# Will this change to a Trainium2 kernel pass its check?

The kernel runs 3 model parts in a row (stable3, qwenmoe, mobilellm) on the 8 cores of one Trainium2 chip. It is written with Tile and Bass and kept as a source tree under src/, which a build step joins into one file. The check builds it, runs it in the instruction-level simulator with the race detector on, and compares the outputs with a reference. The source before the change passes.

## The change

~~~diff
--- a/src/common/exchange.py
+++ b/src/common/exchange.py
@@ -23,16 +23,16 @@
         return self
     def broadcast(self, dst, src, **pattern):
         return self.cc.remote_dma_broadcast_einops(dst, src, remote_sem=self.came, **pattern)
-    def expect(self, count):
-        self.cc.wait_inc(self.came, count, acquire=[t[:] for t in self.tensors])
+    def expect(self, count, hold=False):
+        self.cc.wait_inc(self.came, count, acquire=[t[:] for t in self.tensors], block_collective=hold)
     def rows_to_owners(self, dst, src):
         n = 0
         for half in range(2):
             rows = slice(48 * half, 48 * half + 48)
             n += self.broadcast(dst[rows, :], src[rows, :], rearrange="R (S t) n -> S (R t) n", sizes={"t": 6})
         self.expect(n)
-    def features_to_owners(self, dst, src, width):
-        self.expect(self.broadcast(dst[:], src[0:48, 0:CORES * width], rearrange="R q (S n) -> S q R n", sizes={"n": width}))
+    def features_to_owners(self, dst, src, width, hold=False):
+        self.expect(self.broadcast(dst[:], src[0:48, 0:CORES * width], rearrange="R q (S n) -> S q R n", sizes={"n": width}), hold)
     def sequences_to_owners(self, dst, src):
         self.expect(self.broadcast(dst[:].bitcast(F32), src[:].bitcast(F32), rearrange="R (S t) n -> S (R t) n", sizes={"t": 6}))
     def slots_to_all(self, dst, src):
--- a/src/mobilellm/mlp.py
+++ b/src/mobilellm/mlp.py
@@ -13,7 +13,7 @@
     rstd = pool.inc(nc.gpsimd.tensor_tensor(out=st[:48, 51:52], in0=st[:48, 50:51], in1=mem["minus_half"][:48, 0:1], op=ALU.pow))
     pool.wait(nc.vector, rstd)
     return dve.inc(nc.vector.tensor_scalar(out=mem["rdiag"][:], in0=kit.c32["ident"][:48, 0:48], scalar1=st[:48, 51:52], scalar2=None, op0=ALU.mult))
-def run(kit):
+def run(kit, upto):
     nc, mem, stream = kit.nc, kit.mem, kit.stream
     pe, act, dve, freed = (kit.lines[n] for n in ("pe", "act", "dve", "freed"))
     r3 = mem["r4"][:].rearrange("p (o t) -> p o t", o=1).broadcast_to([128, HID, 48])
@@ -26,6 +26,8 @@
                     h = mem["h4a"][:, k, :] if k < 8 else mem["h4b"][:]
                     mm = nc.tensor.matmul(mem.bank[b][:, 48 * m:48 * m + 48], lhsT=w[:, k, 128 * m:128 * m + 128], rhs=h,
                                           start=k == 0, stop=k == TILES - 1)
+                    if m == k == 0 and name == "gate":
+                        stream.issue(upto, hold=(pe, pe.inc(mm)))
             stream.free(mm, f"mo_{name}")
             if name == "gate":
                 dve.wait(nc.tensor, diag)
--- a/src/qwenmoe/config.py
+++ b/src/qwenmoe/config.py
@@ -24,8 +24,7 @@
     for e in range(EXPERTS):
         w = matrix(ins, "down", e)
         main, tail = w[0:256].rearrange("(k p) n -> p k n", p=128), w[256:352]
-        halves = [slice(0, 1024), slice(1024, 2048)]
-        out.append(Load(f"qw_down{e}0", [128, 2, D], lambda t, main=main: [(t[..., c], main[..., c]) for c in halves]))
-        out.append(Load(f"qw_down{e}1", [96, 1, D], lambda t, tail=tail: [(t[:, 0, c], tail[:, c]) for c in halves]))
+        out.append(Load(f"qw_down{e}0", [128, 2, D], lambda t, main=main: [(t[:], main)]))
+        out.append(Load(f"qw_down{e}1", [96, 1, D], lambda t, tail=tail: [(t[:, 0, :], tail)]))
     return out
 
--- a/src/schedule.py
+++ b/src/schedule.py
@@ -16,9 +16,9 @@
 from src.stable3 import rest as stable3_rest
 def loads(ins):
     return (stable3_config.loads(ins) + qwenmoe_config.loads_in(ins) + qwenmoe_config.loads_down(ins)
-            + mobilellm_config.loads_project(ins) + mobilellm_config.loads_mlp(ins) + mobilellm_config.loads_past(ins, "k")
-            + mobilellm_config.loads_past(ins, "v") + stable3_rest.loads(ins) + mobilellm_config.loads_out(ins))
-LATE = ["mo_gate", "mo_up", "mo_down"]
+            + mobilellm_config.loads_project(ins) + mobilellm_config.loads_past(ins, "k") + mobilellm_config.loads_past(ins, "v")
+            + stable3_rest.loads(ins) + mobilellm_config.loads_out(ins) + mobilellm_config.loads_mlp(ins))
+LATE = []
 def run(tc, ins, outs):
     kit = Kit(tc, ins, outs)
     mem = kit.mem = Arena(kit.nc)
@@ -30,27 +30,27 @@
         second_layer(kit, mem, x)
         third_layer(kit, mem, x)
 def first_layer(kit, mem, x):
-    stable3.run(kit, "qw_up11")
+    stable3.run(kit, "qw_gate21")
     x.at("y0 parts").rows_to_owners(mem["got1"], mem["part1"])
 def second_layer(kit, mem, x):
     vectors.spread(kit)
     head.run(kit)
     x.at("h2").slots_to_all(mem["ht2"], mem["h2t"])
-    qwenmoe.run(kit, "mo_down")
-    x.at("y1 parts").features_to_owners(mem["gotf"], mem["part2"], MINE)
+    qwenmoe.run(kit, "mo_k")
+    x.at("y1 parts").features_to_owners(mem["gotf"], mem["part2"], MINE, hold=True)
+    x.at("y1 row parts").rows_to_owners(mem["got2"], mem["part2"])
 def third_layer(kit, mem, x):
     nc, outs = kit.nc, kit.outs
-    project.run(kit, "mo_k")
+    project.run(kit, "mo_v")
     x.at("qkv parts").sequences_to_owners(mem["gq"], mem["pq"])
     keys.run(kit)
-    attend.run(kit, "mo_o")
-    x.at("y1 row parts").rows_to_owners(mem["got2"], mem["part2"])
+    attend.run(kit, "mo_up")
     x.at("mix").slots_to_all(mem["mt_all"], mem["mt"])
     outputs.rows(kit, "y1", "got2", 4, 5)
     stable3_rest.run(kit)
     out.run(kit)
     x.at("h4").mine_to_all(mem["h4a"], mem["h4b"], mem["pay"], mem["ss_row"], mem["ss_all"])
-    mlp.run(kit)
+    mlp.run(kit, "mo_down")
     x.at("rest parts").rows_to_owners(mem["got_o"], mem["part_o"])
     x.at("rows").to_rank0(row_pieces(mem["out0"], mem["y0"], 4, 512) + row_pieces(mem["out1"], mem["y1"], 4, 512))
     nc.sync.dma_start(out=outs[0][:, 0:2048], in_=mem["out0"][:])
--- a/src/stable3/config.py
+++ b/src/stable3/config.py
@@ -18,7 +18,7 @@
     wd = ins["stable3_w_down"]
     for d in range(3):
         src = wd[256 * d:256 * d + 256, 0:MAIN].rearrange("(k p) n -> p k n", p=128)
-        out.append(Load(f"st_down{d}", [128, PER_LOAD, MAIN], lambda t, src=src: [(t[..., a:a + 1024], src[..., a:a + 1024]) for a in (0, 1024)]))
-    out.append(Load("st_down3", [96, 1, MAIN], lambda t: [(t[:, 0, a:a + 1024], wd[768:864, a:a + 1024]) for a in (0, 1024)]))
+        out.append(Load(f"st_down{d}", [128, PER_LOAD, MAIN], lambda t, src=src: [(t[:], src)]))
+    out.append(Load("st_down3", [96, 1, MAIN], lambda t: [(t[:, 0, :], wd[768:864, 0:MAIN])]))
     return out
 
~~~

## Review

The change moves loads in src/schedule.py, adds hold to expect and moves an issue into src/mobilellm/mlp.py. Which files make up src/, and where do the stream and the exchange lie?

~~~text
$ wc -l src/*
    1 src/NAME
  206 src/build.py
   57 src/common/arena.py
   33 src/common/consts.py
   61 src/common/exchange.py
   12 src/common/kit.py
   30 src/common/lines.py
   12 src/common/outputs.py
   26 src/common/shards.py
   77 src/common/stream.py
   59 src/common/vectors.py
    3 src/common/warm.py
    6 src/main.py
  131 src/mobilellm/attend.py
   37 src/mobilellm/config.py
   17 src/mobilellm/finish.py
   37 src/mobilellm/keys.py
   65 src/mobilellm/mlp.py
   35 src/mobilellm/out.py
   60 src/mobilellm/project.py
   30 src/qwenmoe/config.py
   34 src/qwenmoe/down.py
   51 src/qwenmoe/experts.py
   50 src/qwenmoe/head.py
   26 src/qwenmoe/layer.py
   64 src/schedule.py
   23 src/stable3/config.py
   31 src/stable3/down.py
   44 src/stable3/gate_up.py
   35 src/stable3/layer.py
   59 src/stable3/norm.py
   23 src/stable3/rest.py
 1435 total
~~~

The list gave 32 files, among them src/common/stream.py with 77 lines and src/common/exchange.py with 61. How does the stream place a load in memory, on which queue and semaphore, and what do issue, hold and free do?

~~~text
$ cat -n src/common/stream.py | sed -n '1,77p'
1	from dataclasses import dataclass, field
2	from src.common.arena import RING, size_of
3	from src.common.kit import BF16
4	from src.common.lines import Line
5	SEMS = 16
6	@dataclass
7	class Load:
8	    name: str
9	    shape: list
10	    pieces: object
11	    tensor: object = None
12	    ready: int = 0
13	    line: object = None
14	    rank: int = 0
15	    after: int = -1
16	    dmas: list = field(default_factory=list)
17	class Stream:
18	    def __init__(self, kit, loads, late):
19	        self.kit, self.loads, self.issued, self.released = kit, loads, 0, 0
20	        self.by_name = {ld.name: ld for ld in loads}
21	        self.order = [ld for ld in loads if ld.name not in late] + [self.by_name[n] for n in late]
22	        for i, ld in enumerate(self.order):
23	            ld.rank = i
24	        self.lines = [Line(kit.tc, f"load{i}") for i in range(SEMS)]
25	        for line in self.lines:
26	            kit.lines[line.name] = line
27	        self.freed = kit.lines["freed"] = Line(kit.tc, "freed")
28	        self.plan()
29	    def plan(self):
30	        at, spans, counts = 0, [], [0] * SEMS
31	        for i, ld in enumerate(self.loads):
32	            n = size_of(ld.shape, BF16)
33	            if at + n > RING:
34	                at = 0
35	            ld.tensor = self.kit.mem.put(f"w{i}", ld.shape, BF16, self.kit.mem.ring_at + at)
36	            over = [self.loads[k].rank for k, (a, b) in enumerate(spans) if a < at + n and at < b]
37	            if i >= SEMS:
38	                over.append(self.loads[i - SEMS].rank)
39	            ld.after = max(over, default=-1)
40	            spans.append((at, at + n))
41	            at += n
42	            ld.line, ld.dmas = self.lines[i % SEMS], ld.pieces(ld.tensor)
43	            counts[i % SEMS] += 16 * len(ld.dmas)
44	            ld.ready = counts[i % SEMS]
45	        for i in range(1, len(self.loads)):
46	            self.loads[i].after = max(self.loads[i].after, self.loads[i - 1].after)
47	    def issue(self, upto, hold=None):
48	        sync = self.kit.nc.sync
49	        if hold:
50	            hold[0].wait(sync, hold[1])
51	        last = self.loads.index(self.by_name[upto])
52	        while self.issued <= last:
53	            ld = self.loads[self.issued]
54	            if ld.after >= 0:
55	                self.freed.wait(sync, ld.after + 1)
56	            for dst, src in ld.dmas:
57	                count = ld.line.inc(sync.dma_start(out=dst, in_=src), 16)
58	            assert count == ld.ready
59	            self.issued += 1
60	    def wait(self, engine, name):
61	        ld = self.by_name[name]
62	        ld.line.wait(engine, ld.ready)
63	        return ld.tensor
64	    def free(self, inst, name):
65	        assert self.order[self.released].name == name, (name, self.order[self.released].name)
66	        self.released += 1
67	        self.freed.inc(inst)
68	    def count_of(self, name):
69	        return self.by_name[name].rank + 1
70	    def begin(self):
71	        self.first = self.released, self.issued
72	    def ends(self, sec):
73	        for i in range(self.first[0], self.released):
74	            sec.ends(self.freed, i + 1, self.order[i].tensor)
75	        for ld in self.loads[self.first[1]:self.issued]:
76	            if ld.rank >= self.released:
77	                sec.ends(ld.line, ld.ready, ld.tensor)
~~~

The list placed the exchange in src/common/exchange.py with 61 lines. Which semaphore do the broadcasts use, and which tensors does each expect acquire?

~~~text
$ cat -n src/common/exchange.py | sed -n '1,61p'
1	import concourse.bass as bass
2	from concourse.engine_type import EngineType
3	from concourse.replica_groups import get_cc_xor_peer_info
4	from src.common.kit import CORES, F32
5	LANDINGS = {
6	    "y0 parts": ("got1",), "h2": ("ht2",), "y1 parts": ("gotf",), "qkv parts": ("gq",), "y1 row parts": ("got2",), "mix": ("mt_all",),
7	    "rows": ("out0", "out1"), "h4": ("h4a", "h4b", "ss_all"), "rest parts": ("got_o",), "mlp parts": ("got4",), "rest rows": ("out0r",),
8	    "y2 rows": ("out2",),
9	}
10	class Exchange:
11	    def __init__(self, kit):
12	        self.kit, self.mem = kit, kit.mem
13	        names = dict.fromkeys(t for ts in LANDINGS.values() for t in ts)
14	        self.opened = kit.tc.collective(replica_groups=[list(range(CORES))], shared_outs=[kit.mem[t][:] for t in names], sems=len(LANDINGS))
15	    def __enter__(self):
16	        self.cc = self.opened.__enter__()
17	        self.sem = dict(zip(LANDINGS, self.cc.sems))
18	        return self
19	    def __exit__(self, *what):
20	        return self.opened.__exit__(*what)
21	    def at(self, name):
22	        self.came, self.tensors = self.sem[name], [self.mem[t] for t in LANDINGS[name]]
23	        return self
24	    def broadcast(self, dst, src, **pattern):
25	        return self.cc.remote_dma_broadcast_einops(dst, src, remote_sem=self.came, **pattern)
26	    def expect(self, count):
27	        self.cc.wait_inc(self.came, count, acquire=[t[:] for t in self.tensors])
28	    def rows_to_owners(self, dst, src):
29	        n = 0
30	        for half in range(2):
31	            rows = slice(48 * half, 48 * half + 48)
32	            n += self.broadcast(dst[rows, :], src[rows, :], rearrange="R (S t) n -> S (R t) n", sizes={"t": 6})
33	        self.expect(n)
34	    def features_to_owners(self, dst, src, width):
35	        self.expect(self.broadcast(dst[:], src[0:48, 0:CORES * width], rearrange="R q (S n) -> S q R n", sizes={"n": width}))
36	    def sequences_to_owners(self, dst, src):
37	        self.expect(self.broadcast(dst[:].bitcast(F32), src[:].bitcast(F32), rearrange="R (S t) n -> S (R t) n", sizes={"t": 6}))
38	    def slots_to_all(self, dst, src):
39	        flat = src[:] if len(src.shape) == 2 else src[:].rearrange("p k t -> p (k t)")
40	        self.expect(self.broadcast(dst[:], flat, repeat="R p f -> S p R f"))
41	    def mine_to_all(self, slots, stack, pay, row, rows):
42	        n = self.broadcast(slots[:], pay[:, 0, :], repeat="R p f -> S p R f")
43	        n += self.broadcast(stack[:], pay[:16, 1, :], repeat="R q f -> S (R q) f")
44	        n += self.broadcast(rows[:], row[:], repeat="R o f -> S (R o) f")
45	        self.expect(n)
46	    def to_rank0(self, pieces):
47	        for arm in self.kit.tc.SwitchCoreId([EngineType.Pool], n=128):
48	            rank = arm.logical % CORES
49	            peer = get_cc_xor_peer_info(arm.logical, rank, node_id_4=arm.node_id_4)
50	            to = {"rid": peer.peer_routing_id, "pnc": peer.peer_pid, "write_sem": self.came.sem}
51	            moves = [([bass.Src(src)], [bass.Dst(place(rank), **to)]) for place, src in pieces]
52	            engines = [e for e in range(16) if peer.peer_dma_mask >> e & 1]
53	            hands = [moves[i::len(engines)] for i in range(min(len(engines), len(moves)))]
54	            self.cc.remote_dma_fused([bass.RemoteDMATransfer(pieces=hand, dma_engine_mask=1 << e) for e, hand in zip(engines, hands)])
55	            if rank == 0:
56	                come = [get_cc_xor_peer_info(arm.logical + r, r, node_id_4=arm.node_id_4).peer_dma_mask for r in range(CORES)]
57	                self.expect(sum(min(bin(m).count("1"), len(moves)) for m in come))
58	def row_pieces(out, src, blocks, width, first=0):
59	    def place(half, n):
60	        return lambda r: out[48 * half + 6 * r:48 * half + 6 * r + 6, first + width * n:first + width * n + width]
61	    return [(place(half, n), src[32 * n + 6 * half:32 * n + 6 * half + 6, 0:width]) for n in range(blocks) for half in range(2)]
~~~

The list placed the memory layout in src/common/arena.py with 57 lines. Where do the tensors lie, and which of them share bytes with others or with the stream's ring?

~~~text
$ cat -n src/common/arena.py | sed -n '1,57p'
1	from contextlib import ExitStack
2	from src.common.consts import WIDTH
3	from src.common.kit import BF16, F32
4	FIXED = {
5	    "tab32": ([128, WIDTH], F32), "tab16": ([128, WIDTH], BF16), "place": ([128, 4, 96], BF16), "minus_half": ([128, 12], F32),
6	    "stat": ([128, 64], F32), "x_all": ([96, 2560], BF16), "vec_in": ([10, 512], BF16), "rows": ([4, 864], BF16), "gates_in": ([96, 3], BF16), "vec1f": ([128, 2, 20], F32),
7	    "hid1": ([128, 7, 96], BF16), "y0": ([128, 512], BF16), "gain2": ([128, 512], BF16), "gates": ([128, 3, 96], F32),
8	    "hid2": ([128, 12, 96], BF16), "part2": ([96, 2048], BF16), "part_o": ([96, 512], BF16),
9	    "got2": ([96, 2048], BF16), "got_o": ([96, 512], BF16), "y1": ([128, 512], BF16), "y0r": ([32, 512], BF16),
10	    "xt": ([128, 2, 48], BF16), "xg": ([128, 2, 48], BF16), "sq3": ([128, 2, 48], F32), "ga": ([128, 2], F32), "turn": ([128, 128], BF16),
11	    "gm": ([128, 2], F32), "qk": ([128, 384], BF16), "v_new": ([32, 384], BF16), "qt": ([128, 3, 4, 6], BF16),
12	    "p": ([108, 193], F32), "pb": ([108, 193], BF16), "pt": ([96, 2, 108], BF16), "dg": ([108, 108], BF16), "pn": ([6, 108], BF16),
13	    "mt": ([128, 9, 6], BF16), "mt_all": ([128, 8, 54], BF16), "x2": ([128, 2, 48], F32), "sq4": ([128, 2, 48], F32), "pay": ([128, 2, 48], BF16),
14	    "ss_row": ([1, 48], F32), "ss_all": ([8, 48], F32), "h4a": ([128, 8, 48], BF16), "h4b": ([128, 48], BF16), "rdiag": ([48, 48], F32),
15	    "r4": ([128, 48], F32), "gate4": ([128, 144], F32), "up4": ([128, 144], F32), "silu4": ([128, 144], F32), "hid4": ([128, 3, 48], BF16),
16	    "part4": ([48, 1152], BF16), "got4": ([48, 8, 144], BF16), "y2": ([48, 144], BF16), "out2": ([48, 1152], BF16),
17	    "got1": ([96, 2048], BF16), "ht2": ([128, 8, 192], BF16), "gotf": ([48, 8, 144], BF16), "gq": ([48, 1922], BF16),
18	    "out0": ([96, 2048], BF16), "out0r": ([96, 512], BF16), "out1": ([96, 2048], BF16),
19	}
20	ZONES = {
21	    "low": {
22	        "z1": (0, [96, 2560], BF16), "ht1": (5120, [128, 20, 96], BF16), "silu1": (8960, [128, 672], F32), "part1": (11648, [96, 2048], BF16),
23	        "kt": (0, [128, 18, 194], BF16), "sparse": (7008, [128, 18 * 134], BF16), "pq": (11840, [48, 1922], BF16), 
24	    },
25	    "high": {
26	        "h2": (0, [128, 512], BF16), "h2t": (1024, [128, 16, 12], BF16), "turn_parts": (1408, [128, 2, 128], F32), "sq2": (2432, [128, 512], F32),
27	        "place32": (4480, [128, 4, 96], F32),
28	        "silu2": (0, [128, 2, 288], F32), "tmp2": (2304, [128, 288], F32),
29	    },
30	}
31	RING = 112 * 1024
32	def size_of(shape, dtype):
33	    n = 4 if dtype == F32 else 2
34	    for d in shape[1:]:
35	        n *= d
36	    return -(-n // 32) * 32
37	class Arena:
38	    def __init__(self, nc):
39	        self.nc, self.stack, self.t = nc, ExitStack(), {}
40	        self.start = -(-nc.sbuf_base // 32) * 32
41	        at = 0
42	        for name, (shape, dtype) in FIXED.items():
43	            self.put(name, shape, dtype, at)
44	            at += size_of(shape, dtype)
45	        for uses in ZONES.values():
46	            for name, (offset, shape, dtype) in uses.items():
47	                self.put(name, shape, dtype, at + offset)
48	            at += max(offset + size_of(shape, dtype) for offset, shape, dtype in uses.values())
49	        self.ring_at = at
50	        self.total = at + RING
51	        self.fence = self.stack.enter_context(nc.sbuf_tensor("arena", [128, self.total // 2], BF16))
52	        self.bank = [self.stack.enter_context(nc.psum_tensor(f"bank{i}", [128, 512], F32)) for i in range(8)]
53	    def put(self, name, shape, dtype, at):
54	        self.t[name] = self.nc.alloc_sbuf_tensor_at(name, shape, dtype, offset=self.start + at)
55	        return self.t[name]
56	    def __getitem__(self, name):
57	        return self.t[name]
~~~

Stream.free asserts the release order against order (stream.py lines 64-67), and issue waits freed to ld.after + 1 on sync (lines 54-57); FIXED tensors in the arena are laid end to end. The schedule lists mo_gate, mo_up and mo_down as LATE before the change, and stream.py line 46 makes after monotonic. With LATE empty, rank equals list index. How large are the loads of src/mobilellm/config.py, and in which order are they named?

~~~text
$ cat -n src/mobilellm/config.py | sed -n '1,37p'
1	from src.common.stream import Load
2	D, MINE = 1152, 144
3	SEQ, GROUPS, HEADS, E = 6, 6, 3, 64
4	PAIRS = SEQ * GROUPS // 2
5	PITCH = 134
6	KEYS = 193
7	NEW = 96
8	TILES = 9
9	HID = 3
10	ROWS_MINE = [(0, 128), (128, 16)]
11	PROJECT = (0, 1, 2, 3, 4)
12	XT, SQ, SPARE = 7, 6, 5
13	KEY_FLIP = (5, 6)
14	def loads_project(ins):
15	    def pieces(t):
16	        out = []
17	        for i, (first, rows) in enumerate(ROWS_MINE):
18	            at = 0
19	            for name, width in (("q", D), ("k", 384), ("v", 384)):
20	                out.append((t[:rows, i, at:at + width], ins[f"mobilellm_w_{name}"][first:first + rows, :]))
21	                at += width
22	        return out
23	    return [Load("mo_qkv", [128, 2, 1920], pieces)]
24	def loads_past(ins, name):
25	    src = ins[f"mobilellm_{name}_past"].rearrange("b g (p h) e -> p (b g) (h e)", h=2)
26	    return [Load(f"mo_{name}", [96, 36, 128], lambda t: [(t[:], src)])]
27	def loads_out(ins):
28	    src = ins["mobilellm_w_o"].rearrange("(k p) n -> p k n", p=128)
29	    return [Load("mo_o", [128, TILES, MINE], lambda t: [(t[:], src)])]
30	def loads_mlp(ins):
31	    out = []
32	    for name in ("gate", "up"):
33	        w = ins[f"mobilellm_w_{name}"].rearrange("(r f) n -> r f n", f=MINE)
34	        main, rest = w[:, 0:128].rearrange("r p n -> p r n"), w[:, 128:MINE]
35	        out.append(Load(f"mo_{name}", [128, TILES, 384], lambda t, main=main, rest=rest: [(t[:, 0:8, :], main), (t[:, 8, :], rest)]))
36	    wd = ins["mobilellm_w_down"].rearrange("(k p) n -> p k n", p=128)
37	    return out + [Load("mo_down", [128, HID, D], lambda t: [(t[:], wd)])]
~~~

The arena gives RING as 112 * 1024 bytes (line 31), and plan puts loads in list order. What shapes and pieces do the loads of src/qwenmoe/config.py have, which count against each load semaphore?

~~~text
$ cat -n src/qwenmoe/config.py | sed -n '1,30p'
1	from src.common.stream import Load
2	D, F = 2048, 352
3	EXPERTS = 4
4	J = 2
5	CHUNKS = 8
6	HID = [128, 128, 96]
7	GATE, UP = (0, 2), (1, 3)
8	HALVES = 2
9	STEP = CHUNKS // HALVES
10	DOWN = (4, 5, 6, 7)
11	def matrix(ins, name, e):
12	    return ins[f"qwenmoe_w_{name}"][e] if e < 3 else ins[f"qwenmoe_w_s{name[0]}"]
13	def loads_in(ins):
14	    out = []
15	    for e in range(EXPERTS):
16	        for name in ("gate", "up"):
17	            w = matrix(ins, name, e).rearrange("(c p j) n -> p c (j n)", p=128, j=J)
18	            for h in range(HALVES):
19	                src = w[:, STEP * h:STEP * h + STEP]
20	                out.append(Load(f"qw_{name}{e}{h}", [128, STEP, J * F], lambda t, src=src: [(t[:], src)]))
21	    return out
22	def loads_down(ins):
23	    out = []
24	    for e in range(EXPERTS):
25	        w = matrix(ins, "down", e)
26	        main, tail = w[0:256].rearrange("(k p) n -> p k n", p=128), w[256:352]
27	        halves = [slice(0, 1024), slice(1024, 2048)]
28	        out.append(Load(f"qw_down{e}0", [128, 2, D], lambda t, main=main: [(t[..., c], main[..., c]) for c in halves]))
29	        out.append(Load(f"qw_down{e}1", [96, 1, D], lambda t, tail=tail: [(t[:, 0, c], tail[:, c]) for c in halves]))
30	    return out
~~~

The plan adds 16 per piece and issue asserts the same count (stream.py lines 43 and 58). What shapes and pieces do the loads of src/stable3/config.py have?

~~~text
$ cat -n src/stable3/config.py | sed -n '1,23p'
1	from src.common.stream import Load
2	D, F = 2560, 864
3	CHUNKS, J = 5, 4
4	TILES = CHUNKS * J
5	HID = [128] * 6 + [96]
6	GATE, UP = (0, 1), (2, 3)
7	FLIP = (4, 5, 6, 7)
8	VEC = 0
9	DOWN = (4, 5, 6, 7)
10	MAIN = 2048
11	PER_LOAD = 2
12	def loads(ins):
13	    out = []
14	    for c in range(CHUNKS):
15	        for name in ("gate", "up"):
16	            w = ins[f"stable3_w_{name}"].rearrange("(c p j) n -> c p (j n)", p=128, j=J)[c]
17	            out.append(Load(f"st_{name}{c}", [128, J * F], lambda t, w=w: [(t[:], w)]))
18	    wd = ins["stable3_w_down"]
19	    for d in range(3):
20	        src = wd[256 * d:256 * d + 256, 0:MAIN].rearrange("(k p) n -> p k n", p=128)
21	        out.append(Load(f"st_down{d}", [128, PER_LOAD, MAIN], lambda t, src=src: [(t[..., a:a + 1024], src[..., a:a + 1024]) for a in (0, 1024)]))
22	    out.append(Load("st_down3", [96, 1, MAIN], lambda t: [(t[:, 0, a:a + 1024], wd[768:864, a:a + 1024]) for a in (0, 1024)]))
23	    return out
~~~

The schedule runs stable3_rest between attend and out and lists its loads before those of out. Which loads does src/stable3/rest.py name, in which order does it free them, and what does it issue?

~~~text
$ cat -n src/stable3/rest.py | sed -n '1,23p'
1	from src.common.lines import section
2	from src.common.stream import Load
3	from src.stable3.config import HID, MAIN
4	BANK = 3
5	def loads(ins):
6	    wd = ins["stable3_w_down"]
7	    src = wd[0:768, MAIN:].rearrange("(k p) n -> p k n", p=128)
8	    return [Load("st_rest", [128, 7, 512], lambda t: [(t[:, 0:6, :], src), (t[:96, 6, :], wd[768:864, MAIN:])])]
9	def run(kit):
10	    nc, mem, lines = kit.nc, kit.mem, kit.lines
11	    dve, freed, stream = lines["dve"], lines["freed"], kit.stream
12	    with section(kit, "st_rest") as sec:
13	        w = stream.wait(nc.tensor, "st_rest")
14	        ps = mem.bank[BANK][:96, :]
15	        nc.tensor.matmul(ps, lhsT=kit.c16["eighth"][:96, 0:96], rhs=mem["x_all"][:, MAIN:], start=True, stop=False)
16	        for i in range(7):
17	            mm = nc.tensor.matmul(ps, lhsT=mem["hid1"][:HID[i], i, :], rhs=w[:HID[i], i, :], start=False, stop=i == 6)
18	        stream.free(mm, "st_rest")
19	        freed.wait(nc.vector, stream.count_of("st_rest"))
20	        done = dve.inc(nc.vector.tensor_copy(out=mem["part_o"][:], in_=ps))
21	        for name in ("x_all", "hid1", "tab16", "part_o"):
22	            sec.ends(dve, done, mem[name])
23	        sec.ends(dve, done, mem.bank[BANK])
~~~

The change adds an issue with a hold on pe to src/mobilellm/mlp.py while stream.issue runs on sync. Which engines do the matmuls and waits of the whole file stand on, and where are the loads freed?

~~~text
$ cat -n src/mobilellm/mlp.py | sed -n '1,65p'
1	from src.common.kit import ACT, ALU
2	from src.common.lines import section
3	from src.common.warm import warm
4	from src.mobilellm.config import D, HID, SPARE, TILES
5	GATE, UP, SUM, SCALE, DOWN = 0, 1, 2, 3, (4, 7, 2)
6	def scale(kit):
7	    nc, mem, st = kit.nc, kit.mem, kit.mem["stat"]
8	    pe, dve, pool = (kit.lines[n] for n in ("pe", "dve", "pool"))
9	    total = pe.inc(nc.tensor.matmul(mem.bank[SUM][:48, 0:1], lhsT=mem["ss_all"][:], rhs=kit.c32["ones"][:8, 0:1], start=True, stop=True))
10	    pe.wait(nc.vector, total)
11	    var = dve.inc(nc.vector.tensor_scalar(out=st[:48, 50:51], in0=mem.bank[SUM][:48, 0:1], scalar1=1.0 / D, scalar2=1e-6, op0=ALU.mult, op1=ALU.add))
12	    dve.wait(nc.gpsimd, var)
13	    rstd = pool.inc(nc.gpsimd.tensor_tensor(out=st[:48, 51:52], in0=st[:48, 50:51], in1=mem["minus_half"][:48, 0:1], op=ALU.pow))
14	    pool.wait(nc.vector, rstd)
15	    return dve.inc(nc.vector.tensor_scalar(out=mem["rdiag"][:], in0=kit.c32["ident"][:48, 0:48], scalar1=st[:48, 51:52], scalar2=None, op0=ALU.mult))
16	def run(kit):
17	    nc, mem, stream = kit.nc, kit.mem, kit.stream
18	    pe, act, dve, freed = (kit.lines[n] for n in ("pe", "act", "dve", "freed"))
19	    r3 = mem["r4"][:].rearrange("p (o t) -> p o t", o=1).broadcast_to([128, HID, 48])
20	    with section(kit, "mo_mlp") as sec:
21	        diag = scale(kit)
22	        for name, b in (("gate", GATE), ("up", UP)):
23	            w = stream.wait(nc.tensor, f"mo_{name}")
24	            for m in range(HID):
25	                for k in range(TILES):
26	                    h = mem["h4a"][:, k, :] if k < 8 else mem["h4b"][:]
27	                    mm = nc.tensor.matmul(mem.bank[b][:, 48 * m:48 * m + 48], lhsT=w[:, k, 128 * m:128 * m + 128], rhs=h,
28	                                          start=k == 0, stop=k == TILES - 1)
29	            stream.free(mm, f"mo_{name}")
30	            if name == "gate":
31	                dve.wait(nc.tensor, diag)
32	                spread = pe.inc(nc.tensor.matmul(mem.bank[SCALE][:, 0:48], lhsT=kit.c32["ones"][:48, :], rhs=mem["rdiag"][:], start=True, stop=True))
33	        pe.wait(nc.vector, spread)
34	        dve.wait(nc.vector, dve.inc(nc.vector.tensor_copy(out=mem["r4"][:], in_=mem.bank[SCALE][:, 0:48])))
35	        scaled = []
36	        for name, b in (("gate", GATE), ("up", UP)):
37	            freed.wait(nc.vector, stream.count_of(f"mo_{name}"))
38	            out = mem[f"{name}4"][:].rearrange("p (m t) -> p m t", m=HID)
39	            scaled.append(dve.inc(nc.vector.tensor_tensor(out=out, in0=mem.bank[b][:, 0:144].rearrange("p (m t) -> p m t", m=HID), in1=r3, op=ALU.mult)))
40	        dve.wait(nc.scalar, scaled[0])
41	        silu = act.inc(nc.scalar.activation(out=mem["silu4"][:], in_=mem["gate4"][:], func=ACT.Silu))
42	        act.wait(nc.vector, silu)
43	        dve.wait(nc.vector, scaled[1])
44	        hid = dve.inc(nc.vector.tensor_tensor(out=mem["hid4"][:].rearrange("p m t -> p (m t)"), in0=mem["silu4"][:], in1=mem["up4"][:], op=ALU.mult))
45	        warm(kit, SPARE, 4)
46	        w = stream.wait(nc.tensor, "mo_down")
47	        dve.wait(nc.tensor, hid)
48	        done = []
49	        for c, b in enumerate(DOWN):
50	            for m in range(HID):
51	                mm = nc.tensor.matmul(mem.bank[b][:48, 0:384], lhsT=mem["hid4"][:, m, :], rhs=w[:, m, 384 * c:384 * c + 384], start=m == 0, stop=m == HID - 1)
52	            if c < 2:
53	                done.append(pe.inc(mm))
54	        stream.free(mm, "mo_down")
55	        for c, (eng, line, copy) in enumerate(((nc.vector, dve, nc.vector.tensor_copy), (nc.scalar, act, nc.scalar.copy), (nc.vector, dve, nc.vector.tensor_copy))):
56	            if c < 2:
57	                pe.wait(eng, done[c])
58	            else:
59	                freed.wait(eng, stream.count_of("mo_down"))
60	            line.inc(copy(out=mem["part4"][:, 384 * c:384 * c + 384], in_=mem.bank[DOWN[c]][:48, 0:384]))
61	        for line in (dve, act):
62	            for name in ("h4a", "h4b", "ss_all", "stat", "minus_half", "rdiag", "r4", "gate4", "up4", "silu4", "hid4", "part4", "gain2", "tab16", "tab32"):
63	                sec.ends(line, line.total, mem[name])
64	            for b in (GATE, UP, SUM, SCALE, SPARE, *DOWN):
65	                sec.ends(line, line.total, mem.bank[b])
~~~

Where does src/mobilellm/project.py issue its loads, and what holds it?

~~~text
$ cat -n src/mobilellm/project.py | sed -n '1,60p'
1	from src.common.kit import ALU, F32
2	from src.common.lines import section
3	from src.common.warm import warm
4	from src.mobilellm.config import PROJECT, ROWS_MINE, SPARE, SQ, XT
5	def run(kit, upto):
6	    nc, mem, lines, stream = kit.nc, kit.mem, kit.lines, kit.stream
7	    pe, act, dve = lines["pe"], lines["act"], lines["dve"]
8	    got, xt, xg, sq, pq = mem["gotf"], mem["xt"], mem["xg"], mem["sq3"], mem["pq"]
9	    with section(kit, "mo_project") as sec:
10	        for i, (first, rows) in enumerate(ROWS_MINE):
11	            for r in range(8):
12	                mm = nc.tensor.matmul(mem.bank[XT][:rows, 64 * i:64 * i + 48], lhsT=got[:, r, first:first + rows], rhs=kit.c16["ident"][:48, 0:48],
13	                                      start=r == 0, stop=r == 7)
14	        folded = pe.inc(mm)
15	        stream.issue(upto, hold=(pe, folded))
16	        pe.wait(nc.vector, folded)
17	        for i, (first, rows) in enumerate(ROWS_MINE):
18	            copied = nc.vector.tensor_copy(out=xt[:rows, i, :], in_=mem.bank[XT][:rows, 64 * i:64 * i + 48])
19	        dve.wait(nc.vector, dve.inc(copied))
20	        for i, (first, rows) in enumerate(ROWS_MINE):
21	            scaled = nc.vector.tensor_scalar(out=xg[:rows, i, :], in0=xt[:rows, i, :], scalar1=mem["ga"][:rows, i:i + 1], scalar2=None, op0=ALU.mult)
22	        scaled = dve.inc(scaled)
23	        for i, (first, rows) in enumerate(ROWS_MINE):
24	            squared = nc.vector.tensor_tensor(out=sq[:rows, i, :], in0=xt[:rows, i, :], in1=xt[:rows, i, :], op=ALU.mult)
25	        squared = dve.inc(squared)
26	        warm(kit, SPARE, 3)
27	        w = stream.wait(nc.tensor, "mo_qkv")
28	        dve.wait(nc.tensor, scaled)
29	        done = []
30	        for c, b in enumerate(PROJECT):
31	            if c == 2:
32	                dve.wait(nc.tensor, squared)
33	                for i, (first, rows) in enumerate(ROWS_MINE):
34	                    mm = nc.tensor.matmul(mem.bank[SQ][:48, 0:1], lhsT=sq[:rows, i, :], rhs=kit.c32["ones"][:rows, 0:1], start=i == 0, stop=i == 1)
35	                summed = pe.inc(mm)
36	            for i, (first, rows) in enumerate(ROWS_MINE):
37	                rhs = w[:rows, i, 384 * c:384 * c + 384]
38	                if c < 3:
39	                    rhs = rhs.rearrange("p (g h e) -> p h g e", g=2, h=3)
40	                mm = nc.tensor.matmul(mem.bank[b][:48, 0:384], lhsT=xg[:rows, i, :], rhs=rhs, start=i == 0, stop=i == 1)
41	            if c < 4:
42	                done.append(pe.inc(mm))
43	        stream.free(mm, "mo_qkv")
44	        for c, b in enumerate(PROJECT):
45	            if c == 2:
46	                pe.wait(nc.vector, summed)
47	                nc.vector.tensor_copy(out=pq[:, 1920:1922].bitcast(F32), in_=mem.bank[SQ][:48, 0:1])
48	            eng, line, op = ((nc.vector, dve, nc.vector.tensor_copy), (nc.scalar, act, nc.scalar.copy))[c % 2]
49	            if c < 4:
50	                pe.wait(eng, done[c])
51	            else:
52	                lines["freed"].wait(eng, stream.count_of("mo_qkv"))
53	            last = op(out=pq[:, 384 * c:384 * c + 384], in_=mem.bank[b][:48, 0:384])
54	            if c >= 3:
55	                line.inc(last)
56	        for line in (act, dve):
57	            for name in ("gotf", "xt", "xg", "sq3", "pq", "ga", "gain2", "tab16", "tab32"):
58	                sec.ends(line, line.total, mem[name])
59	            for b in (*PROJECT, SQ, XT, SPARE):
60	                sec.ends(line, line.total, mem.bank[b])
~~~

The change makes attend issue up to mo_up in place of mo_o. Where in src/mobilellm/attend.py lines 1 to 50 is the issue held?

~~~text
$ cat -n src/mobilellm/attend.py | sed -n '1,50p'
1	from src.common.kit import ACT, ALU, AX, BF16, F32
2	from src.common.lines import section
3	from src.common.warm import warm
4	from src.mobilellm.config import E, KEYS, NEW, PAIRS, PITCH, SEQ
5	QK, V, SS, FLIP, ROT, SCORES, MIX, PN = (0, 3), 1, 2, 4, 7, 0, 2, 1
6	def queries(kit, upto):
7	    nc, mem = kit.nc, kit.mem
8	    pe, act, dve, pool = (kit.lines[n] for n in ("pe", "act", "dve", "pool"))
9	    gq, st, qk = mem["gq"], mem["stat"], mem["qk"]
10	    fold = kit.c16["fold6"][:48, 0:32]
11	    folded = []
12	    for half, b in enumerate(QK):
13	        for c in range(4):
14	            at = 384 * c + 192 * half
15	            mm = nc.tensor.matmul(mem.bank[b][32 * c:32 * c + 32, 0:192], lhsT=fold, rhs=gq[:, at:at + 192], start=True, stop=True,
16	                                  tile_position=(0, 32 * c))
17	        folded.append(pe.inc(mm))
18	    kit.stream.issue(upto, hold=(pe, folded[0]))
19	    squares = gq[:, 1920:1922].bitcast(F32)
20	    nc.tensor.matmul(mem.bank[SS][:32, 0:1], lhsT=kit.c32["fold6"][:48, 0:32], rhs=squares, start=True, stop=True)
21	    summed = pe.inc(nc.tensor.matmul(mem.bank[SS][:108, 1:2], lhsT=kit.c32["rows18"][:48, :], rhs=squares, start=True, stop=True))
22	    v_folded = pe.inc(nc.tensor.matmul(mem.bank[V][0:32, 0:384], lhsT=fold, rhs=gq[:, 1536:1920], start=True, stop=True))
23	    pe.wait(nc.vector, folded[0])
24	    left = dve.inc(nc.vector.tensor_copy(out=qk[:, 0:192], in_=mem.bank[QK[0]][:, 0:192]))
25	    pe.wait(nc.scalar, folded[1])
26	    right = act.inc(nc.scalar.copy(out=qk[:, 192:384], in_=mem.bank[QK[1]][:, 0:192]))
27	    pe.wait(nc.vector, summed)
28	    nc.vector.tensor_scalar(out=st[:32, 44:45], in0=mem.bank[SS][:32, 0:1], scalar1=1.0 / 1152, scalar2=1e-6, op0=ALU.mult, op1=ALU.add)
29	    var = dve.inc(nc.vector.tensor_scalar(out=st[:108, 45:46], in0=mem.bank[SS][:108, 1:2], scalar1=1.0 / 1152, scalar2=1e-6, op0=ALU.mult, op1=ALU.add))
30	    dve.wait(nc.gpsimd, var)
31	    nc.gpsimd.tensor_tensor(out=st[:108, 47:48], in0=st[:108, 45:46], in1=mem["minus_half"][:108, 0:1], op=ALU.pow)
32	    rstd = pool.inc(nc.gpsimd.tensor_tensor(out=st[:32, 46:47], in0=st[:32, 44:45], in1=mem["minus_half"][:32, 0:1], op=ALU.pow))
33	    dve.wait(nc.tensor, left)
34	    ps = mem.bank[FLIP][:].bitcast(BF16)
35	    for j in range(3):
36	        if j == 1:
37	            act.wait(nc.tensor, right)
38	        op = nc.tensor.transpose(ps[:, 128 * j:128 * j + 128], qk[:, 128 * j:128 * j + 128], kit.c16["ident"])
39	    pe.wait(nc.vector, pe.inc(op))
40	    flipped = dve.inc(nc.vector.tensor_copy(out=mem["qt"][:], in_=ps[:, 0:384].rearrange("p (j c b) -> p j c b", j=3, c=4)[:, :, :, 0:SEQ]))
41	    dve.wait(nc.tensor, flipped)
42	    turned = pe.inc(nc.tensor.matmul(mem.bank[ROT][:, 0:72], lhsT=mem["turn"][:], rhs=mem["qt"][:].rearrange("p j c b -> p (j c b)"), start=True, stop=True))
43	    rot = mem.bank[ROT][:, 0:72].rearrange("p (j c b) -> p j c b", j=3, c=4)
44	    out = []
45	    for g, (eng, line, copy) in enumerate(((nc.vector, dve, nc.vector.tensor_copy), (nc.scalar, act, nc.scalar.copy))):
46	        pe.wait(eng, turned)
47	        rows = slice(64 * g, 64 * g + 64)
48	        dst = mem["sparse"][rows].rearrange("p (b m w) -> p b m w", b=SEQ, m=3)[:, :, :, 3 * g:3 * g + 3]
49	        copy(out=dst, in_=rot[rows, :, 0:3, :].rearrange("p h m b -> p b m h"))
50	        new = mem["kt"][rows].rearrange("p (b m) s -> p b m s", b=SEQ)[:, :, :, NEW]
~~~

Attend holds on folded[0] (line 18). The qwenmoe issue on sync now starts at qw_up20. In which order does src/qwenmoe/experts.py wait for and free the loads, and on which engine?

~~~text
$ cat -n src/qwenmoe/experts.py | sed -n '1,51p'
1	from src.common.kit import ACT, ALU
2	from src.qwenmoe.config import CHUNKS, F, GATE, HALVES, HID, J, STEP, UP
3	def matmuls(kit, e, free):
4	    began = None
5	    nc, mem, stream = kit.nc, kit.mem, kit.stream
6	    ht = mem["ht2"][:].rearrange("p r (k u t) -> p k u r t", k=16, u=2)
7	    for name, bank in (("gate", GATE[e % 2]), ("up", UP[e % 2])):
8	        for line, count in free:
9	            line.wait(nc.tensor, count)
10	        for h in range(HALVES):
11	            load = f"qw_{name}{e}{h}"
12	            w = stream.wait(nc.tensor, load)
13	            for c in range(STEP * h, STEP * h + STEP):
14	                for j in range(J):
15	                    for m, rows in enumerate(HID):
16	                        at = F * j + 128 * m
17	                        mm = nc.tensor.matmul(mem.bank[bank][:rows, 96 * m:96 * m + 96], lhsT=w[:, c % STEP, at:at + rows],
18	                                              rhs=ht[:, J * c + j], start=c == 0 and j == 0 and m == 0,
19	                                              stop=c == CHUNKS - 1 and j == J - 1, skip_group_check=True)
20	                        began = began or kit.lines["pe"].inc(mm)
21	            stream.free(mm, load)
22	        free = []
23	    return began
24	def hidden(kit, e, silu_read, tmp_read):
25	    nc, mem = kit.nc, kit.mem
26	    act, dve, freed = kit.lines["act"], kit.lines["dve"], kit.lines["freed"]
27	    s, tmp = mem["silu2"][:, e % 2, :], mem["tmp2"]
28	    g, u = mem.bank[GATE[e % 2]], mem.bank[UP[e % 2]]
29	    parts = ((128, 0, 192), (96, 192, 288))
30	    freed.wait(nc.scalar, kit.stream.count_of(f"qw_gate{e}1"))
31	    dve.wait(nc.scalar, silu_read)
32	    for rows, a, b in parts:
33	        silu = nc.scalar.activation(out=s[:rows, a:b], in_=g[:rows, a:b], func=ACT.Silu)
34	    silu = act.inc(silu)
35	    act.wait(nc.vector, silu)
36	    dve.wait(nc.vector, tmp_read)
37	    freed.wait(nc.vector, kit.stream.count_of(f"qw_up{e}1"))
38	    hid = mem["hid2"][:, 3 * e:3 * e + 3, :].rearrange("p m t -> p (m t)")
39	    for rows, a, b in parts:
40	        out = tmp if e < 3 else hid
41	        last = nc.vector.tensor_tensor(out=out[:rows, a:b], in0=s[:rows, a:b], in1=u[:rows, a:b], op=ALU.mult)
42	    read = dve.inc(last)
43	    if e == 3:
44	        return silu, read, read
45	    dve.wait(nc.vector, read)
46	    for rows, a, b in parts:
47	        n = (b - a) // 96
48	        gates = mem["gates"][:rows, e:e + 1, :].broadcast_to([rows, n, 96])
49	        last = nc.vector.tensor_tensor(out=hid[:rows, a:b].rearrange("p (n t) -> p n t", n=n), in0=tmp[:rows, a:b].rearrange("p (n t) -> p n t", n=n),
50	                                       in1=gates, op=ALU.mult)
51	    return silu, read, dve.inc(last)
~~~

By plan's terms, new mo_k takes bytes 19968 to 29184 and needs freed 24. Does the check on the changed kernel agree with a pass?

## Verdict

1. The change reorders ring loads, empties LATE, merges split DMAs, issues mo_down inside mlp and sends got2 before project.
2. Ring bytes: the sizes in the three config files and rest.py, placed by plan (stream.py 29-46), put mo_qkv at 12288-19968, then mo_k to 29184, mo_v to 38400, st_rest to 45568, mo_o to 48160, gate to 55072, up to 61984 and down to 68896. The last loads before them in these bytes are ranks 19-29, freed in qwenmoe (experts.py 21).
3. Waits: mo_k has after 23 and waits for freed 24 on sync (stream.py 55). Later ones wait on pe at project.py 15, attend.py 18 and in mlp, behind those frees on the tensor engine.
4. Release order: by the calls of third_layer, qkv, k, v, rest, o, gate, up, down equals the new list, so the assert of stream.py 65 holds.
5. Load semaphores: plan and issue count the same pieces; load i waits for load i-16.
6. Blocking: sync holds for mlp's first gate matmul, which reads h4a and, of the loads, mo_gate alone, issued in attend.
7. Exchange: each landing has its own slot (exchange.py 5-17) and bytes. The wait comes after the core's own y1 send, so no peer is starved.
8. Weightiest: the mo_down write over ranks 28-29. Point 3 closes it. Merged DMA size limits were not read and stay open, likely harmless: st_gate already moves 6912 bytes per row.

Forecast: passes.

## The check

~~~text
tile_stack_stable3_qwenmoe_mobilellm.py: 30 modules, 1261 lines
Relative error of output 0 in the simulator: 3.066e-03
Relative error of output 1 in the simulator: 4.716e-03
Relative error of output 2 in the simulator: 6.289e-03
1 passed
~~~

## What the pass rests on

The check printed 1 passed, with relative errors of 3.066e-03, 4.716e-03 and 6.289e-03, so it agrees with a pass. The choice tested is that attend issues up to mo_up, so that mo_gate is on its way before sync holds in mlp. Does the kernel deadlock when attend stops at mo_o and mlp must issue mo_gate behind its own first matmul?

The issue up to mo_up in attend guards the hold in src/mobilellm/mlp.py. In mlp the sync engine waits on pe for the first gate matmul before it issues what is left up to mo_down. That matmul stands behind the tensor engine's wait for mo_gate. If attend stops at mo_o, mo_gate is among the loads behind the hold: sync waits for the tensor engine, and the tensor engine waits for a load that sync has not issued. Each core should hang in mlp, with waits on pe and on a load semaphore.

~~~diff
--- a/src/schedule.py
+++ b/src/schedule.py
@@ -44,7 +44,7 @@
     project.run(kit, "mo_v")
     x.at("qkv parts").sequences_to_owners(mem["gq"], mem["pq"])
     keys.run(kit)
-    attend.run(kit, "mo_up")
+    attend.run(kit, "mo_o")
     x.at("mix").slots_to_all(mem["mt_all"], mem["mt"])
     outputs.rows(kit, "y1", "got2", 4, 5)
     stable3_rest.run(kit)
~~~

Likely deadlock of the run: the tensor engine waits for the semaphore of mo_gate (load11) while sync waits on pe for the first gate matmul; no outputs are compared.

~~~text
tile_stack_stable3_qwenmoe_mobilellm.py: 30 modules, 1261 lines
E   concourse.bass_interp.DeadlockException: Deadlock detected!
Core 5 deadlocked waiting for Sem106 (pe), sem=51 is_ge 52 in I-1885
Core 5 deadlocked waiting for Sem108 (dve), sem=58 is_ge 60 in I-1956
Core 5 deadlocked waiting for Sem133 (load11), sem=32 is_ge 64 in I-1883
Core 5 deadlocked waiting for Sem107 (act), sem=30 is_ge 32 in I-4447
Core 5 deadlocked waiting for Sem106 (pe), sem=51 is_ge 53 in I-1950
(cores stuck: [0, 1, 2, 3, 4, 5, 6, 7]; every core's waits and its program are in check.log)
1 failed
~~~

## Why

In the changed kernel, attend's call to stream.issue (src/mobilellm/attend.py line 18) runs up to mo_up, so sync issues mo_gate ahead of the new hold in src/mobilellm/mlp.py. That hold waits on pe for the first gate matmul and leaves mo_down as the only load behind it; the matmul reads mo_gate, not mo_down. With attend cut back to mo_o, all eight cores hung; core 5 stood at load11, 32 of the 64 wanted, and at pe, 51 of 52. mo_gate's two pieces add the missing 32 to load11. The runs do not isolate the new ring places, the merged DMAs, the earlier got2 exchange or the block_collective wait.

In these runs, the kernel passed where mo_gate was issued by a call before mlp.run, and hung where sync held its issue behind the matmul that reads it.

Read before the verdict: src/common/stream.py:1-77, src/common/exchange.py:1-61, src/common/arena.py:1-57, src/mobilellm/config.py:1-37, src/qwenmoe/config.py:1-30, src/stable3/config.py:1-23, src/stable3/rest.py:1-23, src/mobilellm/mlp.py:1-65, src/mobilellm/project.py:1-60, src/mobilellm/attend.py:1-50, src/qwenmoe/experts.py:1-51.
